# Will this change to a Trainium2 kernel pass its check?

The kernel runs 3 model parts in a row (cnx2, whispe, mpt1b) on the 8 cores of one Trainium2 chip. It is written with Tile and Bass and kept as a source tree under src/, which a build step joins into one file. The check builds it, runs it in the instruction-level simulator with the race detector on, and compares the outputs with a reference. The source before the change passes.

## The change

~~~diff
--- a/src/cnx2/conv.py
+++ b/src/cnx2/conv.py
@@ -42,7 +42,7 @@
         if k % 4 == 3:
             m_bank.append(pe.mark(m))
             s.done(m_bank[-1], b[1 + k // 4], xT[k // 4])
-    s.last(pe, t["diag"], t["xw"], t["move"], b[0], b[6])
+    s.last(pe, t["diag"], t["xw"], t["move"], t["ident"], t["cols1"], b[0], b[6])
     s.last(dve, t["move32"], t["move"], t["diag"])
     for lane in (act, pool):
         s.last(lane, t["diag"])
--- a/src/cnx2/fold.py
+++ b/src/cnx2/fold.py
@@ -4,4 +4,5 @@
         nc.vector.tensor_mul(t["wdn1"][:, m, :], t["wdn1"][:, m, :], t["ls1"][:])
     m = L.dve.mark(nc.vector.tensor_mul(t["brows"][0:1, :], t["brows"][0:1, :], t["ls1"][0:1, :]))
     s.done(m, t["wdn1"], t["brows"], t["ls1"])
+    L.settle(t["brows"])
 
--- a/src/cnx2/grn.py
+++ b/src/cnx2/grn.py
@@ -8,10 +8,10 @@
     dve.wait(after)
     pool.wait(dve.mark(nc.vector.reduce_sum(tot[:], sq[:].rearrange("p (c m) -> p m c", m=4), axis=AX.X)))
     m = pool.mark(nc.gpsimd.tensor_tensor(size[:], tot[:], t["power"][:, 1:2].to_broadcast([128, 4]), ALU.pow))
-    s.done(m, tot, size)
+    s.done(m, tot, size, t["power"])
     dve.wait(m)
     s.done(dve.mark(nc.vector.tensor_scalar(tot[:], size[:], EPS_GRN, 0.0, ALU.add, ALU.add, accum_out=part[:])), sq, tot, size, part)
-    s.done(dve.mark(nc.vector.tensor_mul(t["gs1"][:], size[:], t["cols2"][:, COL_GRN1:COL_GRN1 + 4])), size, t["gs1"])
+    s.done(dve.mark(nc.vector.tensor_mul(t["gs1"][:], size[:], t["cols2"][:, COL_GRN1:COL_GRN1 + 4])), size, t["gs1"], t["cols2"])
 def send(g):
     g.ex.gather(g.t["allp1"][:], g.t["part1"][:], "R p c -> S p (R c)")
 def scale(g, s):
@@ -19,7 +19,7 @@
     pe, act, dve, pool = L.all
     inv, sc = t["inv1"], t["sc1"]
     m = pe.mark(nc.tensor.matmul(bank[:, 0:8], t["mean4096"][:, :], t["allp1"][:, :], start=True, stop=True))
-    s.done(m, t["allp1"], bank)
+    s.done(m, t["mean4096"], t["allp1"], bank)
     dve.wait(m)
     dve.wait(dve.mark(nc.vector.reduce_sum(inv[:], bank[:, 0:8], axis=AX.X)))
     dve.wait(dve.mark(nc.vector.reciprocal(inv[:], inv[:])))
--- a/src/cnx2/up.py
+++ b/src/cnx2/up.py
@@ -20,7 +20,7 @@
             dve.wait(m_a, (dve, dve.n))
             m_q = dve.mark(nc.vector.scalar_tensor_tensor(t["junk1"][:].rearrange("p (r i) -> p r i", i=ROWS), o, 1.0, o, ALU.mult, ALU.mult, accum_out=sq[:, c * 4 + m:c * 4 + m + 1]))
     s.last(pe, t["wup1a"], t["wup1b"], *(t[f"h1{c}"] for c in range(OWN // ROWS)), *b)
-    s.done(m_a, hid, *b)
+    s.done(m_a, hid, t["cols2"], *b)
     s.done(m_q, hid, sq, t["junk1"])
     return m_q
 
--- a/src/common/consts.py
+++ b/src/common/consts.py
@@ -17,13 +17,14 @@
 def window_table():
     r, i, j = np.arange(8)[:, None, None], np.arange(128)[None, :, None], np.arange(102)[None, None, :]
     return ((92 * r + i == 96 * r - 3 + j) & (i < 124)).astype(np.float32)
-def identities(nc, t):
+def identities(nc, t, lanes):
     make_identity(nc, t["ident"][:])
     nc.vector.memset(t["ones"][:], 1.0)
     nc.vector.memset(t["power"][:, 0:1], -0.5)
     nc.vector.memset(t["power"][:, 1:2], 0.5)
     nc.vector.memset(t["brows"][:], 0.0)
-def selections(nc, t):
+    lanes.settle(t["ident"], t["ones"], t["power"])
+def selections(nc, t, lanes):
     v, ident, sel, selrow = nc.vector, t["ident"], t["sel"], t["selrow"]
     v.memset(t["mean4096"][:], 1.0 / 4096)
     v.memset(t["pick"][:], 0.0)
@@ -42,4 +43,5 @@
     for h in range(2):
         for q in range(2):
             v.tensor_copy(selrow[64 * h:64 * h + 64, h, 64 * q:64 * q + 64], ident[64 * h:64 * h + 64, 64 * h:64 * h + 64])
+    lanes.settle(*(t[n] for n in ("mean4096", "pick", "halves", "sel", "ones32", "ident32", "selrow")))
 
--- a/src/common/norm.py
+++ b/src/common/norm.py
@@ -9,7 +9,7 @@
     L, nc = g.lanes, g.nc
     L.pool.wait(L.dve.mark(nc.vector.tensor_scalar(rs[:], var, eps, None, ALU.add)))
     m = L.pool.mark(nc.gpsimd.tensor_tensor(rs[:], rs[:], power, ALU.pow))
-    s.last(L.pool, rs)
+    s.last(L.pool, rs, g.t["power"])
     return m
 def pair_norm(g, s, key, src, z, src_tensor, eps, after=(), keep=None):
     t, L, nc = g.t, g.lanes, g.nc
--- a/src/common/order.py
+++ b/src/common/order.py
@@ -24,11 +24,14 @@
     def give(self, at, *marks):
         self.credits[at] = marks
 class Section:
-    def __init__(self):
-        self.table, self.tail = {}, []
+    def __init__(self, settled):
+        self.table, self.tail, self.settled, self.read = {}, [], settled, {}
     def done(self, mark, *tensors):
         lane, n = mark
-        self.table.setdefault((lane.sem, n - lane.base), []).extend(t[:] for t in tensors)
+        self.read.update({id(t): t for t in tensors if id(t) in self.settled})
+        tensors = [t for t in tensors if id(t) not in self.settled]
+        if tensors:
+            self.table.setdefault((lane.sem, n - lane.base), []).extend(t[:] for t in tensors)
     def last(self, lane, *tensors):
         self.tail.append((lane, tensors))
 class Lanes:
@@ -38,16 +41,20 @@
         self.pe, self.act, self.dve, self.pool = (
             Lane(tc, e, n) for e, n in ((nc.tensor, "pe"), (nc.scalar, "act"), (nc.vector, "dve"), (nc.gpsimd, "pool")))
         self.all = (self.pe, self.act, self.dve, self.pool)
+        self.settled = set()
+    def settle(self, *tensors):
+        self.settled |= {id(t) for t in tensors}
     @contextmanager
     def section(self, name):
-        s = Section()
+        s = Section(self.settled)
         with self.tc.tile_critical(name=name, done=s.table):
             yield s
             for lane, tensors in s.tail:
                 s.done((lane, lane.n), *tensors)
-            for lane in self.all:
-                if lane.n > lane.base:
-                    s.done((lane, lane.n))
+            used = [lane for lane in self.all if lane.n > lane.base]
+            for lane in used:
+                s.table.setdefault((lane.sem, lane.n - lane.base), [])
+            s.table.setdefault((used[0].sem, 1), []).extend(t[:] for t in s.read.values())
         for lane in self.all:
             lane.base = lane.n
 
--- a/src/common/transpose.py
+++ b/src/common/transpose.py
@@ -25,15 +25,16 @@
                         m = nc.vector.tensor_scalar_mul(out, src, gk) if bk is None else nc.vector.tensor_scalar(out, src, gk, bk, ALU.mult, ALU.add)
                     else:
                         m = nc.scalar.mul(out, src, gk) if bk is None else nc.scalar.activation(out, src, ACT.Identity, bias=bk, scale=gk)
-            s.done(lane.mark(m), *(holds or [outs[c]]), banks[c])
-    s.last(L.pe, z, *(banks[c] for c in chunks))
+            s.done(lane.mark(m), *(holds or [outs[c]]), banks[c], cols)
+    s.last(L.pe, z, t["ident"], *(banks[c] for c in chunks))
 def columns(g, s, rows, n, bank, cols):
     t, L, nc = g.t, g.lanes, g.nc
     ps = bank[:].bitcast(BF)
     m = L.pe.mark(nc.tensor.transpose(ps[:, :n], rows[:n, :], t["ident"][:n, :n]))
-    s.done(m, rows, bank)
+    s.done(m, rows, t["ident"], bank)
     L.dve.wait(m)
     m = L.dve.mark(nc.vector.tensor_copy(cols[:, :n], ps[:, :n]))
     s.done(m, bank, cols)
+    L.settle(cols)
     return m
 
--- a/src/mpt1b/qkv.py
+++ b/src/mpt1b/qkv.py
@@ -7,6 +7,7 @@
     for q in range(2):
         g.nc.gpsimd.iota(t["dist3"][64 * q:64 * q + 64, :], pattern=[[0, 1]], base=q - 128, channel_multiplier=2, allow_small_or_imprecise_dtypes=True)
     g.nc.vector.tensor_scalar_mul(t["bias3"][:], t["slope3"][:], t["dist3"][:, 0:1])
+    g.lanes.settle(t["bias3"])
 def channels(g, s, banks, after):
     t, L, nc = g.t, g.lanes, g.nc
     marks = []
--- a/src/schedule.py
+++ b/src/schedule.py
@@ -31,7 +31,7 @@
     nc, t, st = g.nc, g.t, g.stream
     st.issue("load.window", load1.window(g))
     st.issue("load.vectors1", load1.vectors(g), queue=nc.scalar)
-    consts.identities(nc, t)
+    consts.identities(nc, t, g.lanes)
     with g.lanes.section("begin.warm") as s:
         warm(g, s, 3, g.banks[5], t["brows"], by="ones")
     st.issue("load.up1", load1.up_weights(g))
@@ -49,7 +49,7 @@
         fold(g, s)
         columns(g, s, t["rows2"], config2.N_COLS, b[0], t["cols2"])
     st.issue("load.K0", g.K[:5] + load1.residual(g, "xr1") + load2.qkv_weights(g), after=[t["h12"]])
-    consts.selections(g.nc, t)
+    consts.selections(g.nc, t, L)
     qkv3.slope_bias(g)
     with L.section("cnx2.up") as s:
         mix3.clear_weights(g, s)
~~~

## Review

The diff adds a settled set to Lanes and files settled tensors that a section lists under value 1 of its first used lane. What does order.py hold before the change: how are Lane marks, waits and tables built?

~~~text
$ cat -n src/common/order.py | sed -n '1,70p'
1	from contextlib import contextmanager
2	class Lane:
3	    def __init__(self, tc, engine, name):
4	        self.engine, self.sem, self.n, self.base = engine, tc.alloc_semaphore(name), 0, 0
5	    def mark(self, inst):
6	        inst.then_inc(self.sem, 1)
7	        self.n += 1
8	        return self, self.n
9	    def wait(self, *marks):
10	        need = {}
11	        for lane, n in marks:
12	            need[lane] = max(n, need.get(lane, 0))
13	        for lane, n in need.items():
14	            if n > lane.base:
15	                self.engine.wait_ge(lane.sem, n - lane.base)
16	class Ring:
17	    def __init__(self, *slots):
18	        self.slots, self.credits, self.n = slots, [()] * len(slots), 0
19	    def take(self, lane):
20	        at = self.n % len(self.slots)
21	        self.n += 1
22	        lane.wait(*self.credits[at])
23	        return at, self.slots[at]
24	    def give(self, at, *marks):
25	        self.credits[at] = marks
26	class Section:
27	    def __init__(self):
28	        self.table, self.tail = {}, []
29	    def done(self, mark, *tensors):
30	        lane, n = mark
31	        self.table.setdefault((lane.sem, n - lane.base), []).extend(t[:] for t in tensors)
32	    def last(self, lane, *tensors):
33	        self.tail.append((lane, tensors))
34	class Lanes:
35	    def __init__(self, tc):
36	        nc = tc.nc
37	        self.tc = tc
38	        self.pe, self.act, self.dve, self.pool = (
39	            Lane(tc, e, n) for e, n in ((nc.tensor, "pe"), (nc.scalar, "act"), (nc.vector, "dve"), (nc.gpsimd, "pool")))
40	        self.all = (self.pe, self.act, self.dve, self.pool)
41	    @contextmanager
42	    def section(self, name):
43	        s = Section()
44	        with self.tc.tile_critical(name=name, done=s.table):
45	            yield s
46	            for lane, tensors in s.tail:
47	                s.done((lane, lane.n), *tensors)
48	            for lane in self.all:
49	                if lane.n > lane.base:
50	                    s.done((lane, lane.n))
51	        for lane in self.all:
52	            lane.base = lane.n
~~~

Section.done at lines 29-31 files each tensor under a lane's count and lines 44-50 hand that table to tile_critical as done. The next lines are to show in which order sections run in src/schedule.py and what is issued between them.

~~~text
$ cat -n src/schedule.py | sed -n '1,80p'
1	from src.cnx2 import down as down1, grn, load as load1, norm as norm1
2	from src.cnx2.conv import conv
3	from src.cnx2.fold import fold
4	from src.cnx2.merge import merge
5	from src.cnx2.up import up
6	from src.common import consts
7	from src.common.consts import ACT
8	from src.common.norm import pair_norm
9	from src.common.order import Ring
10	from src.common.transpose import columns, pair_blocks, to_channels
11	from src.common.warm import act_table, warm
12	from src.mpt1b import config as config3, load as load3, mix as mix3, out as out3, qkv as qkv3
13	from src.mpt1b.cache import flip
14	from src.mpt1b.fold import fold as fold3
15	from src.mpt1b.scores import scores
16	from src.whispe import config as config2, load as load2, mlp, mlp_first
17	from src.whispe.attend import Attention
18	from src.whispe.oproj import oproj
19	from src.whispe.qkv import qkv
20	def run(g):
21	    b = g.banks
22	    g.rings = {"flip": Ring(*b[3:7]), "late": Ring(b[3], b[7]), "down1": Ring(*b[0:6]), "down1 rest": Ring(b[1], b[2]), "down2": Ring(*(b[i] for i in (2, 4, 5, 7, 0, 3, 6)))}
23	    begin(g)
24	    layer_1(g)
25	    enter_whispe(g)
26	    first_rows(g)
27	    own_rows(g)
28	    next_token(g)
29	    end(g)
30	def begin(g):
31	    nc, t, st = g.nc, g.t, g.stream
32	    st.issue("load.window", load1.window(g))
33	    st.issue("load.vectors1", load1.vectors(g), queue=nc.scalar)
34	    consts.identities(nc, t)
35	    with g.lanes.section("begin.warm") as s:
36	        warm(g, s, 3, g.banks[5], t["brows"], by="ones")
37	    st.issue("load.up1", load1.up_weights(g))
38	    g.K, g.V = load3.cache(g, "K"), load3.cache(g, "V")
39	    g.wo2, g.mlp2, g.w3 = load2.out_weights(g), load2.mlp(g), load3.weights(g)
40	    st.issue("load.down1", load1.down_weights(g) + load2.vectors(g) + load2.bias_rows(g) + load3.vectors(g))
41	def layer_1(g):
42	    t, b, st, L = g.t, g.banks, g.stream, g.lanes
43	    with L.section("cnx2.rows") as s:
44	        act_table(g, ACT.Gelu_apprx_tanh)
45	        norm1.channels(g, s, norm1.norm(g, s, conv(g, s)))
46	    norm1.send(g)
47	    with L.section("cnx2.gap") as s:
48	        warm(g, s, 14, b[7], t["wup1a"])
49	        fold(g, s)
50	        columns(g, s, t["rows2"], config2.N_COLS, b[0], t["cols2"])
51	    st.issue("load.K0", g.K[:5] + load1.residual(g, "xr1") + load2.qkv_weights(g), after=[t["h12"]])
52	    consts.selections(g.nc, t)
53	    qkv3.slope_bias(g)
54	    with L.section("cnx2.up") as s:
55	        mix3.clear_weights(g, s)
56	        grn.sizes(g, s, up(g, s))
57	    grn.send(g)
58	    with L.section("cnx2.gap2") as s:
59	        flip(g, s, 0)
60	        flip(g, s, 1)
61	        columns(g, s, t["rows3"], 16, b[1], t["cols3"])
62	        warm(g, s, 4, b[7], t["wup1a"])
63	    st.issue("load.K5", g.K[5:] + g.wo2[:1], after=[t["allp1"]])
64	    for c in range(3):
65	        with L.section(f"cnx2.down{c}") as s:
66	            ready = None
67	            if c == 0:
68	                ready = grn.scale(g, s)
69	                act_table(g, ACT.Exp)
70	            down1.down(g, s, c, ready)
71	        down1.send(g, c)
72	    with L.section("cnx2.owned") as s:
73	        down1.down(g, s, 3, only=0)
74	        m = merge(g, s, False, b[6])
75	        m, _ = pair_norm(g, s, "_2", b[6][:], t["z2"], b[6], config2.EPS, [m], keep=t["y0"])
76	        to_whispe = t["z2"], pair_blocks, (b[7], b[0]), [((t["hs2a"], t["hs2b"]), t["cols2"], config2.COL_GA, config2.COL_BA)], ([m], [m])
77	        to_channels(g, s, *to_whispe, chunks=(0,))
78	    with L.section("cnx2.owned2") as s:
79	        to_channels(g, s, *to_whispe, chunks=(1,))
80	def enter_whispe(g):
~~~

The sections' order up to cnx2.owned2 is printed, but not where tiles lie. Where are tiles allocated in src, by address, pool or alias?

~~~text
$ grep -rnE 'alloc_|tile_pool|\.tile\(|sbuf_tensor|psum_tensor|add_manual_dep|\.release|def settle' src
src/common/arena.py:23:        stack.enter_context(nc.sbuf_tensor("arena", [128, SIZE], mybir.dt.uint8))
src/common/arena.py:25:        self.banks = [stack.enter_context(nc.psum_tensor(f"bank{i}", [128, 512], mybir.dt.float32)) for i in range(8)]
src/common/arena.py:32:        return self.nc.alloc_sbuf_tensor_at(name, shape, dtype, offset=self.base + start + at)
src/common/stream.py:5:        self.ring = [tc.alloc_semaphore(f"load{i}") for i in range(self.DEPTH)]
src/common/stream.py:6:        self.gate, self.next = tc.alloc_semaphore("gate"), 0
src/common/order.py:4:        self.engine, self.sem, self.n, self.base = engine, tc.alloc_semaphore(name), 0, 0
~~~

Arena line 32 places tensors by hand through alloc_sbuf_tensor_at. Hazards: an alias of a settled tensor written too early, a rewrite of a settled tensor, an empty used list. How does arena.py place tensors?

~~~text
$ cat -n src/common/arena.py | sed -n '1,60p'
1	from concourse import mybir
2	SIZE = 212480
3	REGIONS, _at = {}, 0
4	for _name, _bytes in (
5	    ("const", 8192),
6	    ("wa", 16384),
7	    ("wb", 38912),
8	    ("ks", 32768),
9	    ("kt", 32768),
10	    ("d", 14336),
11	    ("h1", 12288),
12	    ("hd", 8192),
13	    ("yr", 12288),
14	    ("s1", 12544),
15	    ("s2", 23808),
16	):
17	    REGIONS[_name] = (_at, _bytes)
18	    _at += _bytes
19	assert _at <= SIZE, _at
20	class Arena:
21	    def __init__(self, nc, stack):
22	        self.nc = nc
23	        stack.enter_context(nc.sbuf_tensor("arena", [128, SIZE], mybir.dt.uint8))
24	        self.base = nc.sbuf_base - SIZE
25	        self.banks = [stack.enter_context(nc.psum_tensor(f"bank{i}", [128, 512], mybir.dt.float32)) for i in range(8)]
26	    def place(self, name, region, at, shape, dtype):
27	        size = mybir.dt.size(dtype)
28	        for n in shape[1:]:
29	            size *= n
30	        start, room = REGIONS[region]
31	        assert at % 32 == 0 and at + size <= room, (name, at, size, room)
32	        return self.nc.alloc_sbuf_tensor_at(name, shape, dtype, offset=self.base + start + at)
33	    def place_all(self, plan):
34	        return {n: self.place(n, *where) for n, where in plan.items()}
~~~

The schedule gave the call sites of columns for cols2 and cols3. Which files of src touch brows, ones, power or bias3, or call columns, so that a later rewrite of a settled tensor shows?

~~~text
$ grep -rnE 'brows|"ones"|"power"|bias3|columns\(|fold\(' src
src/mpt1b/mix.py:24:    m = pe.mark(nc.tensor.matmul(b_d[:, :128], t["ones"][:], t["D3"][:], start=True, stop=True))
src/mpt1b/mix.py:25:    s.done(m, t["ones"], t["D3"], b_d)
src/mpt1b/fold.py:2:def fold(g, s, n, alone):
src/mpt1b/scores.py:16:        m = dve.mark(nc.vector.tensor_scalar(S[:, c], b_s[:, c], SCALE, t["bias3"][:, h:h + 1], ALU.mult, ALU.add))
src/mpt1b/scores.py:17:    s.done(m, S, b_s, t["bias3"])
src/mpt1b/qkv.py:9:    g.nc.vector.tensor_scalar_mul(t["bias3"][:], t["slope3"][:], t["dist3"][:, 0:1])
src/cnx2/norm.py:14:    dve.wait(inverse_deviation(g, s, rs, mv[:, 1:2], EPS_NORM, t["power"][:OWN, 0:1]))
src/cnx2/grn.py:10:    m = pool.mark(nc.gpsimd.tensor_tensor(size[:], tot[:], t["power"][:, 1:2].to_broadcast([128, 4]), ALU.pow))
src/cnx2/merge.py:6:    terms = [(lambda h: t["ident"][:96, at:at + rows], lambda h, cols: x[:, cols]), (lambda h: t["pick"][:, 0, :rows], lambda h, cols: t["brows"][:, cols])]
src/cnx2/merge.py:10:    used = [x] + [t[n] for n in ("ident", "pick", "brows", "sel")] + [t[f"yr1{c}"] for c in chunks]
src/cnx2/conv.py:21:    m_cols = columns(g, s, t["rows1"], 72, b[7], t["cols1"])
src/cnx2/conv.py:24:    warm(g, s, 18, b[5], t["ones"])
src/cnx2/fold.py:1:def fold(g, s):
src/cnx2/fold.py:5:    m = L.dve.mark(nc.vector.tensor_mul(t["brows"][0:1, :], t["brows"][0:1, :], t["ls1"][0:1, :]))
src/cnx2/fold.py:6:    s.done(m, t["wdn1"], t["brows"], t["ls1"])
src/schedule.py:36:        warm(g, s, 3, g.banks[5], t["brows"], by="ones")
src/schedule.py:49:        fold(g, s)
src/schedule.py:50:        columns(g, s, t["rows2"], config2.N_COLS, b[0], t["cols2"])
src/schedule.py:61:        columns(g, s, t["rows3"], 16, b[1], t["cols3"])
src/common/transpose.py:30:def columns(g, s, rows, n, bank, cols):
src/common/norm.py:29:    dve.wait(inverse_deviation(g, s, rs, mv[:, 1:2], eps, t["power"][:, 0:1]), *m_k)
src/common/consts.py:10:    "ident": ("const", 0, [128, 128], BF), "ident32": ("const", 256, [128, 128], F32), "ones": ("const", 768, [128, 128], BF),
src/common/consts.py:14:    "bias3": ("const", 4480, [128, 2], F32), "dist3": ("const", 4512, [128, 1], F32), "slope3": ("const", 4544, [128, 2], BF),
src/common/consts.py:15:    "brows": ("const", 4576, [128, 1024], BF), "power": ("const", 6624, [128, 2], F32),
src/common/consts.py:22:    nc.vector.memset(t["ones"][:], 1.0)
src/common/consts.py:23:    nc.vector.memset(t["power"][:, 0:1], -0.5)
src/common/consts.py:24:    nc.vector.memset(t["power"][:, 1:2], 0.5)
src/common/consts.py:25:    nc.vector.memset(t["brows"][:], 0.0)
src/whispe/mlp.py:28:    terms, arrived = [(lambda h: t["pick"][:, ROW_DOWN, :32], lambda h, cols: t["brows"][:, cols])], []
src/whispe/mlp.py:33:    L.dve.wait(add_terms(g, s, bank, places, terms, [t["pick"], t["brows"], t["sel"], *arrived]))
src/whispe/mlp_first.py:8:        nc.tensor.matmul(out, t["brows"][:, cols], t["pick"][:, ROW_UP, :], start=True, stop=False)
src/whispe/mlp_first.py:22:    s.last(pe, *(t[n] for n in ("brows", "pick", "wup2", "hAa", "hAb", "hidA", "wdn2")), b_up, *downs)
src/whispe/mlp_first.py:30:        nc.tensor.matmul(bank[:16, :], t["halves"][:, h, :], t["brows"][:, 512 * h:512 * h + 512], start=(h == 0), stop=False)
src/whispe/mlp_first.py:34:    s.done(m, t["halves"], t["brows"], t["sel"], t["rypAa"], t["rypAb"], bank)
src/whispe/load.py:9:    b, row = g.t["brows"], lambda n: g.ins[n][:].rearrange("(a c) -> a c", a=1)
src/whispe/oproj.py:6:    terms = [(lambda h: t["pick"][:, ROW_O, :], lambda h, cols: t["brows"][:, cols])]
src/whispe/oproj.py:13:    return add_terms(g, s, bank, (slice(0, 64), slice(64, 128)), terms, [mix, res] + [t[n] for n in ("wo2a", "wo2b", "ident", "pick", "brows")])
~~~

The lines in consts.py place ident, ones, bias3, brows and power by offset in region const; brows ends at 4576 + 1024 * 2 = 6624, where power starts. Which plans of src place further tensors in region const?

~~~text
$ grep -rnE '"const"' src
src/mpt1b/plan.py:16:    "rows3": ("const", 7424, [16, 128], BF), "mx3": ("s1", 11520, [128, 1], F32), "sm3": ("s1", 11552, [128, 1], F32),
src/common/arena.py:5:    ("const", 8192),
src/common/consts.py:10:    "ident": ("const", 0, [128, 128], BF), "ident32": ("const", 256, [128, 128], F32), "ones": ("const", 768, [128, 128], BF),
src/common/consts.py:11:    "mean4096": ("const", 1024, [128, 128], F32), "pick": ("const", 1536, [128, 4, 64], BF),
src/common/consts.py:12:    "sel": ("const", 2560, [128, 6, 64], BF), "eps": ("const", 3328, [128, 2], F32),     "selrow": ("const", 3392, [128, 2, 128], BF), "ones32": ("const", 3904, [128, 1], F32), "halves": ("const", 7200, [128, 2, 16], BF), "mod16": ("const", 7296, [128, 16], F32),
src/common/consts.py:13:    "cols1": ("const", 3936, [128, 72], F32), "cols2": ("const", 4224, [128, 48], F32), "cols3": ("const", 4416, [128, 16], F32),
src/common/consts.py:14:    "bias3": ("const", 4480, [128, 2], F32), "dist3": ("const", 4512, [128, 1], F32), "slope3": ("const", 4544, [128, 2], BF),
src/common/consts.py:15:    "brows": ("const", 4576, [128, 1024], BF), "power": ("const", 6624, [128, 2], F32),
~~~

Line 9 of src/whispe/load.py takes brows as b. Which loads write brows?

~~~text
$ cat -n src/whispe/load.py | sed -n '1,50p'
1	from src.whispe.config import ROW_DOWN, ROW_O, ROW_UP, VECTORS
2	def vectors(g):
3	    t, ins, at, parts = g.t, g.ins, 0, []
4	    for name, n in VECTORS:
5	        parts.append((t["rows2"][at:at + n, :], ins[name][:].rearrange("(k c) -> k c", c=128)))
6	        at += n
7	    return [(t["rows2"], parts)]
8	def bias_rows(g):
9	    b, row = g.t["brows"], lambda n: g.ins[n][:].rearrange("(a c) -> a c", a=1)
10	    return [(b, [(b[0:1, :], row("cnx2_b_down0")), (b[32 * ROW_O:32 * ROW_O + 1, :], row("whispe_b_o")),
11	                 (b[32 * ROW_DOWN:32 * ROW_DOWN + 1, :], row("whispe_b_down")), (b[32 * ROW_UP:32 * ROW_UP + 1, :512], row("whispe_b_up"))])]
12	def qkv_weights(g):
13	    t, ins = g.t, g.ins
14	    return [(t["wqkv2"], [(t["wqkv2"][:, i, :, :], by_tile(ins[f"whispe_w_{n}"])) for i, n in enumerate("qkv")])]
15	def out_weights(g):
16	    t, src = g.t, by_tile(g.ins["whispe_w_o"])
17	    return [(t[n], [(t[n][:, k, :], src[:, at + k, :]) for k in range(4)]) for n, at in (("wo2a", 0), ("wo2b", 4))]
18	def mlp(g):
19	    t, up, down = g.t, by_tile(g.ins["whispe_w_up"]), by_tile(g.ins["whispe_w_down"])
20	    return [(t["wup2"], [(t["wup2"][:, k:k + 2, :], up[:, k:k + 2, :]) for k in range(0, 8, 2)]), (t["wdn2"], [(t["wdn2"][:, k, :], down[:, k, :]) for k in range(4)])]
21	def by_tile(w):
22	    return w[:, :].rearrange("(k p) n -> p k n", p=128)
~~~

The offsets printed so far close sharing inside region const. The changed lines of transpose.py add cols and ident to the lists; on which engines does the body of to_channels run?

~~~text
$ cat -n src/common/transpose.py | sed -n '1,40p'
1	from src.common.consts import ACT, ALU, BF
2	def row_blocks(c, rows):
3	    return rows, [(128 * (4 * c + i), [(rows * i, i, 4 * c + i)]) for i in range(4)]
4	def pair_blocks(c):
5	    return 64, [(128 * (2 * c + j), [(128 * j + 64 * h, 2 * j + h, 4 * h + 2 * c + j) for h in range(2)]) for j in range(2)]
6	def to_channels(g, s, z, blocks, banks, sets, after, chunks=(0, 1), holds=None):
7	    t, L, nc = g.t, g.lanes, g.nc
8	    for c in chunks:
9	        lane = (L.dve, L.act)[c]
10	        width, parts = blocks(c)
11	        n, ps, m = z.shape[0], banks[c][:].bitcast(BF), None
12	        L.pe.wait(*after[c])
13	        for at, pieces in parts:
14	            first = pieces[0][0]
15	            m = nc.tensor.transpose(ps[:, first:first + n], z[:, at:at + 128], t["ident"][:n, :n])
16	        lane.wait(L.pe.mark(m))
17	        for outs, cols, gain, bias in sets:
18	            for _, pieces in parts:
19	                for off, place, k in pieces:
20	                    out, src, gk = outs[c][:, place], ps[:, off:off + width], cols[:, gain + k:gain + k + 1]
21	                    if len(out.shape) == 3:
22	                        src = src.rearrange("p (c i) -> p c i", i=out.shape[-1])
23	                    bk = None if bias is None else cols[:, bias + k:bias + k + 1]
24	                    if c == 0:
25	                        m = nc.vector.tensor_scalar_mul(out, src, gk) if bk is None else nc.vector.tensor_scalar(out, src, gk, bk, ALU.mult, ALU.add)
26	                    else:
27	                        m = nc.scalar.mul(out, src, gk) if bk is None else nc.scalar.activation(out, src, ACT.Identity, bias=bk, scale=gk)
28	            s.done(lane.mark(m), *(holds or [outs[c]]), banks[c])
29	    s.last(L.pe, z, *(banks[c] for c in chunks))
30	def columns(g, s, rows, n, bank, cols):
31	    t, L, nc = g.t, g.lanes, g.nc
32	    ps = bank[:].bitcast(BF)
33	    m = L.pe.mark(nc.tensor.transpose(ps[:, :n], rows[:n, :], t["ident"][:n, :n]))
34	    s.done(m, rows, bank)
35	    L.dve.wait(m)
36	    m = L.dve.mark(nc.vector.tensor_copy(cols[:, :n], ps[:, :n]))
37	    s.done(m, bank, cols)
38	    return m
~~~

transpose.py lines 30-38 list cols at the DVE copy before the changed code settles it. How does conv.py read cols1, ident, diag and the banks, and what does it list?

~~~text
$ cat -n src/cnx2/conv.py | sed -n '1,60p'
1	from src.cnx2.config import COL_TAPS, OWN, TAPS, WINDOW
2	from src.common.consts import ACT
3	from src.common.transpose import columns
4	from src.common.warm import warm
5	def diagonals(g, k):
6	    t, L, nc = g.t, g.lanes, g.nc
7	    marks = {}
8	    for j in range(TAPS):
9	        out, tap = t["diag"][:, k * TAPS + j, :], t["cols1"][:, COL_TAPS + j * 8 + k:COL_TAPS + j * 8 + k + 1]
10	        if j < 4 - k % 2:
11	            marks[0] = L.dve.mark(nc.vector.tensor_scalar_mul(out, t["ident"][:], tap))
12	        elif j < 6:
13	            marks[1] = L.act.mark(nc.scalar.activation(out, t["ident"][:], ACT.Copy, scale=tap))
14	        else:
15	            marks[2] = L.pool.mark(nc.gpsimd.tensor_scalar_mul(out, t["ident"][:], tap))
16	    return marks.values()
17	def conv(g, s):
18	    t, L, nc, b = g.t, g.lanes, g.nc, g.banks
19	    pe, act, dve, pool = L.all
20	    xT = t["xT0"], t["xT1"]
21	    m_cols = columns(g, s, t["rows1"], 72, b[7], t["cols1"])
22	    for lane in (act, pool, dve):
23	        lane.wait(m_cols)
24	    warm(g, s, 18, b[5], t["ones"])
25	    m_diag = [diagonals(g, k) for k in range(2)]
26	    pe.wait(dve.mark(nc.vector.tensor_copy(t["move"][:, :], t["move32"][:, :])))
27	    m_x = []
28	    for half, (bank, lane, copy) in enumerate(((b[0], act, nc.scalar.copy), (b[6], dve, nc.vector.tensor_copy))):
29	        for k in range(4):
30	            at = (4 * half + k) * 128
31	            m = nc.tensor.matmul(bank[:, k * WINDOW:(k + 1) * WINDOW], t["xw"][:, at:at + 128], t["move"][:124, :], start=True, stop=True)
32	        lane.wait(pe.mark(m))
33	        m_x.append(lane.mark(copy(xT[half][:].rearrange("p k c -> p (k c)"), bank[:, :4 * WINDOW])))
34	        s.done(m_x[half], bank, xT[half])
35	    m_diag += [diagonals(g, k) for k in range(2, 8)]
36	    m_bank = []
37	    for k in range(8):
38	        pe.wait(m_x[k // 4], *m_diag[k])
39	        o = b[1 + k // 4][:OWN, (k % 4) * 128:(k % 4 + 1) * 128]
40	        for j in range(TAPS):
41	            m = nc.tensor.matmul(o, xT[k // 4][:, k % 4, j:j + OWN], t["diag"][:, k * TAPS + j, :], start=(j == 0), stop=(j == TAPS - 1))
42	        if k % 4 == 3:
43	            m_bank.append(pe.mark(m))
44	            s.done(m_bank[-1], b[1 + k // 4], xT[k // 4])
45	    s.last(pe, t["diag"], t["xw"], t["move"], b[0], b[6])
46	    s.last(dve, t["move32"], t["move"], t["diag"])
47	    for lane in (act, pool):
48	        s.last(lane, t["diag"])
49	    return m_bank
~~~

What does src/common/norm.py list for rs, power, z and keep, and at which marks, since the next sections rely on those values?

~~~text
$ cat -n src/common/norm.py | sed -n '1,60p'
1	from src.common.consts import ALU
2	def stats_plan(names, region, at):
3	    plan = {}
4	    for n in names:
5	        plan["st" + n], plan["mv" + n], plan["rs" + n] = (region, at, [128, 2, 6]), (region, at + 64, [128, 2]), (region, at + 96, [128, 1])
6	        at += 128
7	    return plan
8	def inverse_deviation(g, s, rs, var, eps, power):
9	    L, nc = g.lanes, g.nc
10	    L.pool.wait(L.dve.mark(nc.vector.tensor_scalar(rs[:], var, eps, None, ALU.add)))
11	    m = L.pool.mark(nc.gpsimd.tensor_tensor(rs[:], rs[:], power, ALU.pow))
12	    s.last(L.pool, rs)
13	    return m
14	def pair_norm(g, s, key, src, z, src_tensor, eps, after=(), keep=None):
15	    t, L, nc = g.t, g.lanes, g.nc
16	    act, dve = L.act, L.dve
17	    st, mv, rs = (t[n + key] for n in ("st", "mv", "rs"))
18	    dve.wait(*after)
19	    m = dve.mark(nc.vector.bn_stats(st[:, 0, :], src))
20	    dve.wait(m)
21	    nc.vector.tensor_copy(st[0:64, 1, :], st[64:128, 0, :])
22	    dve.wait(dve.mark(nc.vector.tensor_copy(st[64:128, 1, :], st[0:64, 0, :])))
23	    m_k = ()
24	    if keep is not None:
25	        act.wait(m)
26	        m_k = (act.mark(nc.scalar.copy(keep[:], src)),)
27	        s.done(m_k[0], keep, src_tensor)
28	    dve.wait(dve.mark(nc.vector.bn_aggr(mv[:], st[:])))
29	    dve.wait(inverse_deviation(g, s, rs, mv[:, 1:2], eps, t["power"][:, 0:1]), *m_k)
30	    m = dve.mark(nc.vector.tensor_scalar(z[:], src if keep is None else keep[:], mv[:, 0:1], rs[:, 0:1], ALU.subtract, ALU.mult))
31	    s.done(m, st, mv, rs, z, src_tensor, *([keep] if m_k else []))
32	    return m, m_k
~~~

Before the change cnx2.up lists hid, sq, tot, size, part and gs1 but neither power nor cols2; cnx2.down0 leaves out mean4096. With these listed, does down.py list hid at a value after its last use?

~~~text
$ cat -n src/cnx2/down.py | sed -n '1,60p'
1	from src.cnx2.config import CHUNKS
2	from src.common.partials import tile_sums
3	def down(g, s, c, ready=None, only=None, ring="down1"):
4	    t, pe = g.t, g.lanes.pe
5	    for n, tile in enumerate(CHUNKS[c]):
6	        if only is not None and n != only:
7	            continue
8	        if ready:
9	            pe.wait(*ready[tile // 3])
10	        hid, at = t["hid1"], 128 * tile
11	        m = tile_sums(g, s, lambda k: hid[:, k, at:at + 128], t["wdn1"], g.rings[ring], (t[f"yp1{c}"], n))
12	        s.done(m, hid, t["wdn1"])
13	def send(g, c):
14	    g.ex.scatter(g.t[f"yr1{c}"][:], g.t[f"yp1{c}"][:], "R (S i) t c -> S (R i) t c", sizes={"i": 16})
~~~

grn.py is printed only in part. What does scale wait for, and are hid1, inv, sc and gs1 listed at marks after their last access in cnx2.down0?

~~~text
$ cat -n src/cnx2/grn.py | sed -n '1,45p'
1	from src.cnx2.config import EPS_GRN
2	from src.common.consts import ALU, AX
3	from src.whispe.config import COL_GRN1
4	def sizes(g, s, after):
5	    t, L, nc = g.t, g.lanes, g.nc
6	    dve, pool = L.dve, L.pool
7	    sq, tot, size, part = (t[n] for n in ("sq1", "tot1", "size1", "part1"))
8	    dve.wait(after)
9	    pool.wait(dve.mark(nc.vector.reduce_sum(tot[:], sq[:].rearrange("p (c m) -> p m c", m=4), axis=AX.X)))
10	    m = pool.mark(nc.gpsimd.tensor_tensor(size[:], tot[:], t["power"][:, 1:2].to_broadcast([128, 4]), ALU.pow))
11	    s.done(m, tot, size)
12	    dve.wait(m)
13	    s.done(dve.mark(nc.vector.tensor_scalar(tot[:], size[:], EPS_GRN, 0.0, ALU.add, ALU.add, accum_out=part[:])), sq, tot, size, part)
14	    s.done(dve.mark(nc.vector.tensor_mul(t["gs1"][:], size[:], t["cols2"][:, COL_GRN1:COL_GRN1 + 4])), size, t["gs1"])
15	def send(g):
16	    g.ex.gather(g.t["allp1"][:], g.t["part1"][:], "R p c -> S p (R c)")
17	def scale(g, s):
18	    t, L, nc, bank = g.t, g.lanes, g.nc, g.banks[7]
19	    pe, act, dve, pool = L.all
20	    inv, sc = t["inv1"], t["sc1"]
21	    m = pe.mark(nc.tensor.matmul(bank[:, 0:8], t["mean4096"][:, :], t["allp1"][:, :], start=True, stop=True))
22	    s.done(m, t["allp1"], bank)
23	    dve.wait(m)
24	    dve.wait(dve.mark(nc.vector.reduce_sum(inv[:], bank[:, 0:8], axis=AX.X)))
25	    dve.wait(dve.mark(nc.vector.reciprocal(inv[:], inv[:])))
26	    m = dve.mark(nc.vector.tensor_scalar(sc[:], t["gs1"][:], inv[:, 0:1], 1.0, ALU.mult, ALU.add))
27	    s.done(m, t["gs1"], inv, bank)
28	    dve.wait(m)
29	    act.wait(m)
30	    ready = []
31	    for hid in (t["hid1"][:, :, 384 * h:384 * h + 384] for h in range(2)):
32	        for m in range(3):
33	            k_d = dve.mark(nc.vector.tensor_scalar_mul(hid[:, m, :], hid[:, m, :], sc[:, m:m + 1]))
34	        k_a = act.mark(nc.scalar.mul(hid[:, 3, :], hid[:, 3, :], sc[:, 3:4]))
35	        s.done(k_d, t["hid1"], sc)
36	        s.done(k_a, t["hid1"], sc)
37	        ready.append((k_d, k_a))
38	    return ready
~~~

The lines did not show the engine of every mark. Does the changed kernel pass the check?

## Verdict

1. The change puts constants that get no later write in a settled set and files those that a section lists under value 1 of its first used lane. It also lists power, cols2 and mean4096 where they were left out.
2. Early release breaks a later write. Region const was searched: consts.py 10-15 and rows3 at 7424 share no bytes (brows ends at 4576 + 2048 = 6624, where power starts), and arena.py 31 bounds each placement. Closed.
3. Rewrites: brows is written by consts.py 25, load.py 9-11 (issued at schedule.py 40) and fold.py 5 (schedule.py 49), all before or at its settling. Columns is called once each for cols1, cols2 and cols3; bias3 and the selections are settled after their writes. Closed.
4. Reads after the write: transpose.py 36-37 and fold.py 5-6 file the write at its DVE mark before settling, so later sections still wait for it. conv.py 22-23 waits inside the section. Closed.
5. Counts: lanes add 1 per mark and the largest value stays lane.n - base, so value 1 is reachable. A section without marks would fail at used[0]; not every body was read, likely none.
6. Heaviest: listing what was left out may expose other early values. norm.py 27-31, grn.py 10-37 and down.py 12 list their tensors after the last use; the other bodies were not all read, so this stays open, but likely holds.

Forecast: passes.

## The check

~~~text
tile_stack_cnx2_whispe_mpt1b.py: 40 modules, 1324 lines
Relative error of output 0 in the simulator: 2.859e-03
Relative error of output 1 in the simulator: 4.538e-03
Relative error of output 2 in the simulator: 5.964e-03
1 passed
~~~

## What the pass rests on

The check passed, so the hazard that item 6 left open, values listed too early, did not fire. Changed columns files the DVE write of cols before settling it. Which banks does up.py use, and do other waits order its ACT read of cols2 behind that write?

~~~text
$ cat -n src/cnx2/up.py | sed -n '1,26p'
1	from src.cnx2.config import OWN, ROWS
2	from src.common.consts import ACT, ALU
3	from src.whispe.config import COL_UP1
4	def up(g, s):
5	    t, L, nc, b = g.t, g.lanes, g.nc, g.banks
6	    pe, act, dve, pool = L.all
7	    hid, sq, n = t["hid1"], t["sq1"], 8 * ROWS
8	    gelu = []
9	    for c in range(OWN // ROWS):
10	        h1 = t[f"h1{c}"]
11	        for m in range(4):
12	            bank = b[(4 * c + m) % 8]
13	            pe.wait(*gelu[4 * c + m - 8:][:1] if c > 1 else ())
14	            for k in range(8):
15	                mm = nc.tensor.matmul(bank[:, :n], t["wup1" + "ab"[k // 4]][:, k % 4, m * 128:(m + 1) * 128], h1[:, :, k, :], start=(k == 0), stop=(k == 7))
16	            act.wait(pe.mark(mm))
17	            o = hid[:, m, :].rearrange("p (r c i) -> p c r i", r=8, i=ROWS)[:, c]
18	            m_a = act.mark(nc.scalar.activation(o, bank[:, :n].rearrange("p (r i) -> p r i", i=ROWS), ACT.Gelu_apprx_tanh, bias=t["cols2"][:, COL_UP1 + m:COL_UP1 + m + 1]))
19	            gelu.append(m_a)
20	            dve.wait(m_a, (dve, dve.n))
21	            m_q = dve.mark(nc.vector.scalar_tensor_tensor(t["junk1"][:].rearrange("p (r i) -> p r i", i=ROWS), o, 1.0, o, ALU.mult, ALU.mult, accum_out=sq[:, c * 4 + m:c * 4 + m + 1]))
22	    s.last(pe, t["wup1a"], t["wup1b"], *(t[f"h1{c}"] for c in range(OWN // ROWS)), *b)
23	    s.done(m_a, hid, t["cols2"], *b)
24	    s.done(m_q, hid, sq, t["junk1"])
25	    return m_q
~~~

The passing columns is now in src. Where do done and settle stand in its exact printed lines, so that their order can be judged?

~~~text
$ cat -n src/common/transpose.py | sed -n '26,42p'
26	                    else:
27	                        m = nc.scalar.mul(out, src, gk) if bk is None else nc.scalar.activation(out, src, ACT.Identity, bias=bk, scale=gk)
28	            s.done(lane.mark(m), *(holds or [outs[c]]), banks[c], cols)
29	    s.last(L.pe, z, t["ident"], *(banks[c] for c in chunks))
30	def columns(g, s, rows, n, bank, cols):
31	    t, L, nc = g.t, g.lanes, g.nc
32	    ps = bank[:].bitcast(BF)
33	    m = L.pe.mark(nc.tensor.transpose(ps[:, :n], rows[:n, :], t["ident"][:n, :n]))
34	    s.done(m, rows, t["ident"], bank)
35	    L.dve.wait(m)
36	    m = L.dve.mark(nc.vector.tensor_copy(cols[:, :n], ps[:, :n]))
37	    s.done(m, bank, cols)
38	    L.settle(cols)
39	    return m
~~~

The section code of the changed kernel is now in src. What are its exact lines, above all the filter in done and the entry at value 1?

~~~text
$ cat -n src/common/order.py | sed -n '26,60p'
26	class Section:
27	    def __init__(self, settled):
28	        self.table, self.tail, self.settled, self.read = {}, [], settled, {}
29	    def done(self, mark, *tensors):
30	        lane, n = mark
31	        self.read.update({id(t): t for t in tensors if id(t) in self.settled})
32	        tensors = [t for t in tensors if id(t) not in self.settled]
33	        if tensors:
34	            self.table.setdefault((lane.sem, n - lane.base), []).extend(t[:] for t in tensors)
35	    def last(self, lane, *tensors):
36	        self.tail.append((lane, tensors))
37	class Lanes:
38	    def __init__(self, tc):
39	        nc = tc.nc
40	        self.tc = tc
41	        self.pe, self.act, self.dve, self.pool = (
42	            Lane(tc, e, n) for e, n in ((nc.tensor, "pe"), (nc.scalar, "act"), (nc.vector, "dve"), (nc.gpsimd, "pool")))
43	        self.all = (self.pe, self.act, self.dve, self.pool)
44	        self.settled = set()
45	    def settle(self, *tensors):
46	        self.settled |= {id(t) for t in tensors}
47	    @contextmanager
48	    def section(self, name):
49	        s = Section(self.settled)
50	        with self.tc.tile_critical(name=name, done=s.table):
51	            yield s
52	            for lane, tensors in s.tail:
53	                s.done((lane, lane.n), *tensors)
54	            used = [lane for lane in self.all if lane.n > lane.base]
55	            for lane in used:
56	                s.table.setdefault((lane.sem, lane.n - lane.base), [])
57	            s.table.setdefault((used[0].sem, 1), []).extend(t[:] for t in s.read.values())
58	        for lane in self.all:
59	            lane.base = lane.n
~~~

up.py takes bank b[0] first, which columns files at its DVE mark for cols2, so reordering settle there likely stays hidden. order.py 31-32 puts settled tensors alone into s.read, which line 57 files at value 1. Does the kernel need that membership test?

Lines 31 and 32 of order.py move a tensor from its own mark to s.read, and so to value 1 of the first used lane, just when it is settled, that is, written for the last time before. The test keeps each tensor that a section still writes, such as hid1, the yp1 tensors or the normalised rows, at its true mark. Without it, the sends and later sections wait for one early PE mark, while ACT and DVE may still be writing. The kernel should then fail with a data race, likely first at a send's read of a section's output.

~~~diff
--- a/src/common/order.py
+++ b/src/common/order.py
@@ -28,8 +28,8 @@
         self.table, self.tail, self.settled, self.read = {}, [], settled, {}
     def done(self, mark, *tensors):
         lane, n = mark
-        self.read.update({id(t): t for t in tensors if id(t) in self.settled})
-        tensors = [t for t in tensors if id(t) not in self.settled]
+        self.read.update({id(t): t for t in tensors})
+        tensors = []
         if tensors:
             self.table.setdefault((lane.sem, n - lane.base), []).extend(t[:] for t in tensors)
     def last(self, lane, *tensors):
~~~

The build should pass and the simulator's race detector likely stops the run with RaceCondition on an SBUF tensor written in cnx2.rows and sent or read after it; a read of unwritten bytes is the second possibility.

~~~text
tile_stack_cnx2_whispe_mpt1b.py: 40 modules, 1324 lines
E   concourse.bass_interp.WorkerRaceCondition: Worker process crashed during simulation: 1 (exit code 1), 2 (exit code 1), 3 (exit code 1), 5 (exit code 1), 7 (exit code 1)
E   Worker 1 raised bass_rust.RaceCondition: Single-core race (core 0)
E   READ(timed_kernel/hs1_133) without proper synchronization with prior op WRITE(timed_kernel/hs1_133) which is DVE instruction #42, but this READ is only synchronized with DVE instructions through #39.
E   Prior Instruction I-540 : DVE TensorScalarPtr wait:S[pe]>=8 out=[dt.bfloat16@timed_kernel/hs1_133_set:[[768, 128], [256, 3], [1, 32]]] in=[dt.bfloat16@bank3_set:[[1024, 128], [1, 96]], dt.float32@timed_kernel/cols1_105_set+56:[[72, 128], [1, 1]], dt.float32@timed_kernel/cols1_105_set+64:[[72, 128], [1, 1]]] op0=AluOpType.mult reverse0=False op1=AluOpType.add reverse1=False apply_transpose=False is_tensor_scalar_addr=False is_scalar_tensor_tensor=False is_tensor_tensor_scan=False negate_second_output=False  layer=timed_kernel
E   Current Instruction I-559 :  PL RemoteDMABroadcastHostgenTriggerAnt wait:S[monotonic_255]>=R[Pool_monotonic_255_cnt] out=[dt.bfloat16@timed_kernel/h10_127_set:[[2048, 128], [1, 2048]]] in=[dt.bfloat16@timed_kernel/hs1_133_set:[[768, 128], [1, 256]]] contiguous_bytes=512 remote_sem=146 remote_sem_name=collective_0_88 local_sem_update=SyncUpdate(sync_type='semaphore', id=181, ant_name='DMAHOSTGEN1_88', update_mode='sem-add-imm', update_value=16, update_reg=None) src_stride_d=0 src_stride_i=262144 src_stride_j=0 dst_stride_s=512 dst_stride_i=262144 dst_stride_j=0 dim_i=128 dim_j=1 dst_shared=False cce=0 cce_dtype=0 replica_group_size=8 port_peer_only=False  layer=timed_kernel
E   Prior WRITE AP: PhysicalAccessPattern(ap=[[768, 128], [256, 3], [1, 32]], offset=0, dtype=dt.bfloat16, dynamic_ap_info=None, memref='timed_kernel/hs1_133', memsetref='timed_kernel/hs1_133_set', shape_register=None, bass_ap=None)
E   Current READ AP: PhysicalAccessPattern(ap=[[768, 128], [1, 256]], offset=0, dtype=dt.bfloat16, dynamic_ap_info=None, memref='timed_kernel/hs1_133', memsetref='timed_kernel/hs1_133_set', shape_register=None, bass_ap=None)
E   Shadow view of prior WRITE:275
E   Shadow view of current READ:335
E   Prior Instruction Traceback:
E     File "test_sim_stack_cnx2_whispe_mpt1b.py", line 1161, in test_tile_stack_cnx2_whispe_mpt1b
E       _rtest()
E     File "test_sim_stack_cnx2_whispe_mpt1b.py", line 867, in test_tile_stack_cnx2_whispe_mpt1b
E       _ret = tile_stack_cnx2_whispe_mpt1b_kernel(tc, ins, outs)
E     File "src/main.py:37, in tile_stack_cnx2_whispe_mpt1b_kernel
E       schedule__run(g)
E     File "src/schedule.py:24, in schedule__run
E       schedule__layer_1(g)
E     File "src/schedule.py:45, in schedule__layer_1
E       cnx2_norm__channels(g, s, cnx2_norm__norm(g, s, cnx2_conv__conv(g, s)))
E     File "src/cnx2/norm.py:25, in cnx2_norm__channels
E       common_transpose__to_channels(g, s, t["z1"], lambda c: common_transpose__row_blocks(c, cnx2_config__OWN), g.banks[3:5], sets, after, holds=[t["hs1"]])
E     File "src/common/transpose.py:25, in common_transpose__to_channels
E       m = nc.vector.tensor_scalar_mul(out, src, gk) if bk is None else nc.vector.tensor_scalar(out, src, gk, bk, common_consts__ALU.mult, common_consts__ALU.add)
E   Current Instruction Traceback:
E     File "test_sim_stack_cnx2_whispe_mpt1b.py", line 1161, in test_tile_stack_cnx2_whispe_mpt1b
E       _rtest()
E     File "test_sim_stack_cnx2_whispe_mpt1b.py", line 867, in test_tile_stack_cnx2_whispe_mpt1b
E       _ret = tile_stack_cnx2_whispe_mpt1b_kernel(tc, ins, outs)
E     File "src/main.py:37, in tile_stack_cnx2_whispe_mpt1b_kernel
E       schedule__run(g)
E     File "src/schedule.py:24, in schedule__run
E       schedule__layer_1(g)
E     File "src/schedule.py:46, in schedule__layer_1
E       cnx2_norm__send(g)
E     File "src/cnx2/norm.py:28, in cnx2_norm__send
E       g.ex.gather(g.t[f"h1{c}"][:], g.t["hs1"][:, c], "R p k i -> S p R k i")
E     File "src/common/exchange.py:13, in gather
E       self._send(dst, src, alone, repeat=pattern, sizes=sizes)
E     File "src/common/exchange.py:10, in _send
...
E     File "concourse/bass.py", line 830, in remote_dma_broadcast_einops
E   caused by RuntimeError: in instruction I-559: OpDebugInfo(OpDebugInfoData { op_name: None, tensorizer_id: None, filename: Some("tile_stack_cnx2_whispe_mpt1b.py"), lineno: Some(48), bass_funcname: Some("common_exchange__Exchange._send"), kernel_name: Some("test_tile_stack_cnx2_whispe_mpt1b:timed_kernel"), 
E   (The other workers' errors are in this exception's `raised`, and on stderr.)
1 failed
~~~

## Why

In src/common/order.py, Section.done keeps settled tensors in s.read, and Lanes.section files them under value 1 of the first used lane, which is PE in cnx2.rows; unsettled tensors keep the marks given to done. columns and fold file their DVE writes of cols and brows before settling them. With the membership test removed, every listed tensor went to value 1, and the run stopped with RaceCondition: the read of hs1 in norm1.send was synchronized with DVE only through #39, while its write was DVE instruction #42. The runs do not isolate whether the order of done and settle, or listing power, cols2 and mean4096, matters to the pass. In these runs, filing hs1 at its DVE and ACT marks in to_channels held, and filing it at value 1 of PE failed.

Read before the verdict: src/common/order.py:1-70, src/schedule.py:1-80, src/common/arena.py:1-60, src/whispe/load.py:1-50, src/common/transpose.py:1-40, src/cnx2/conv.py:1-60, src/common/norm.py:1-60, src/cnx2/down.py:1-60, src/cnx2/grn.py:1-45.
